# Will this change to a Trainium2 kernel pass its check?

The kernel runs 3 model parts in a row (llama1b, internvit, internlm) on the 8 cores of one Trainium2 chip. It is written with Tile and Bass and kept as a source tree under src/, which a build step joins into one file. The check builds it, runs it in the instruction-level simulator with the race detector on, and compares the outputs with a reference. The source before the change passes.

## The change

~~~diff
--- a/src/common/attention.py
+++ b/src/common/attention.py
@@ -27,7 +27,7 @@
         for a, _ in blocks(keys, P):
             flip(kit, ps[:, a : a + P], item["p"][:, a : a + P])
         item["pT"] = kit.arena.get(self.prefix + ".pT", [P, keys], BF16)
-        (kit.nc.scalar.copy if item["n"] % 5 == 4 else kit.nc.vector.tensor_copy)(item["pT"][:], ps[:])
+        (kit.nc.scalar.copy if item["n"] % 5 in (1, 4) else kit.nc.vector.tensor_copy)(item["pT"][:], ps[:])
     def product(self, item):
         h, n = item["h"], self.keys(item["i"]) // P
         for j in range(n):
@@ -38,15 +38,17 @@
         item["mix"] = kit.arena.get(self.prefix + ".mix", [P, n, 64], BF16)
         av = item["av"][:].rearrange("p (h e) -> p h e", h=n)
         kit.nc.vector.tensor_tensor(out=item["mix"][:], in0=av, in1=stat[:, 1, :n].unsqueeze(2).to_broadcast([P, n, 64]), op=ALU.mult)
-    def finish(self, item):
-        ps = self.bank(item, 1, [P, self.heads // 2, P], BF16)
+    def finish(self, item, then):
+        ps = self.bank(dict(i=then, n=item["n"]), 1, [P, self.heads // 2, P], BF16)
         for a in range(self.heads // 2):
             flip(self.kit, ps[:, a, :], item["mix"][:, 2 * a : 2 * a + 2, :].rearrange("p h e -> p (h e)"))
         self.put(item["i"], ps)
     def run(self, tiles):
         todo, items = [(i, h) for i in tiles for h in range(self.heads)], []
         last = lambda n: 0 <= n < len(todo) and todo[n][1] == self.heads - 1
-        for n in range(len(todo) + 5):
+        for n in range(len(todo) + 6):
+            if last(n - 5):
+                self.finish(items[n - 5], todo[min(n, len(todo) - 1)][0])
             if n < len(todo):
                 i, h = todo[n]
                 if h == 0:
@@ -60,6 +62,4 @@
                 self.product(items[n - 3])
             if last(n - 3):
                 self.divide(items[n - 3])
-            if last(n - 4):
-                self.finish(items[n - 4])
 
--- a/src/llama1b/load.py
+++ b/src/llama1b/load.py
@@ -1,5 +1,4 @@
 from src.common import norms
-from src.common.arena import Banks
 from src.common.base import BF16, F32, P
 from src.common.flip import flip, put
 from src.llama1b.config import D, EPS, HALF, KD, TILES
@@ -16,19 +15,15 @@
         fetch_tile(k, s, t)
 def fetch_tile(k, s, t):
     k.stream.start(s.x[t], k.ins["llama1b_x"][t * P : (t + 1) * P, :])
-def run(k, s):
-    nc, arena = k.nc, k.arena
-    banks, s.r = Banks(arena, "flip", 0, 5), arena.get("l.r", [P, 2, 8], F32)
-    s.xT = [arena.get(f"l.xT{c}", [P, KD, HALF], BF16) for c in range(2)]
-    for c in range(2):
-        if c == 0:
-            factors(k, s, c)
-        for f in range(KD):
-            ps = banks.get([P, HALF], BF16)
-            for i in range(3):
-                flip(k, ps[:, i * P : (i + 1) * P], s.x[3 * c + i][:].rearrange("t (p k) -> t k p", k=KD)[:, f, :])
-            put(k, s.xT[c][:, f, :], ps[:], s.g_a[:, f : f + 1], engine="scalar" if f % 3 == 2 else "vector")
-            yield
+def start(k, s):
+    s.r, s.xT = k.arena.get("l.r", [P, 2, 8], F32), [k.arena.get(f"l.xT{c}", [P, KD, HALF], BF16) for c in range(2)]
+def run(k, s, c, banks):
+    for f in range(KD):
+        ps = banks.get([P, HALF], BF16)
+        for i in range(3):
+            flip(k, ps[:, i * P : (i + 1) * P], s.x[3 * c + i][:].rearrange("t (p k) -> t k p", k=KD)[:, f, :])
+        put(k, s.xT[c][:, f, :], ps[:], s.g_a[:, f : f + 1], engine="scalar" if f % 3 == 2 else "vector")
+        yield
 def factors(k, s, c):
     for t in range(3 * c, 3 * c + 3):
         norms.squares(k, s.r[:, 0, t : t + 1], s.x[t][:], k.arena.get("l.junk", [P, D], BF16)[:])
--- a/src/llama1b/plan.py
+++ b/src/llama1b/plan.py
@@ -4,9 +4,9 @@
     ("l.w_o", 2 * D * 2, 8, "load", "l.up0"), ("l.w_gate0", 8 * HID, 2, "l.attn0", "l.up1"), ("l.w_up0", 8 * HID, 2, "l.attn0", "l.up1"),
     ("l.w_gate1", 8 * HID, 2, "l.attn1", "l.up1b"), ("l.w_up1", 8 * HID, 2, "l.attn1", "l.up1b"),
     ("l.w_down", 2 * D * 2, 4, "l.down0", "l.down1"),
-    ("l.x", D * 2, 3, "load", "load"), ("l.x1h", D * 2, 3, "load", "l.qkv"), ("l.junk", D * 2, 1, "load", "l.attn0"), ("l.g_raw", 32, 1, "load", "load"), ("l.g_a", 64, 1, "load", "load"), ("l.r", 64, 1, "load", "l.attn0"),
-    ("l.xT0", KD * HALF * 2, 1, "load", "l.qkv"), ("l.xT1", KD * HALF * 2, 1, "load", "l.attn0"), ("l.diag", 512, 2, "load", "l.attn0"),
-    ("l.trig", TILES * 64, 2, "load", "l.qkv"), ("l.trig4", TILES * 256, 2, "load", "l.qkv"), ("l.trigT", T * 2, 2, "load", "l.attn0"), ("l.trigR", HALF * 4, 2, "load", "l.attn0"),
+    ("l.x", D * 2, 3, "load", "load"), ("l.x1h", D * 2, 3, "load", "l.qkv"), ("l.junk", D * 2, 1, "load", "l.attn0"), ("l.g_raw", 32, 1, "load", "load"), ("l.g_a", 64, 1, "load", "l.qkv"), ("l.r", 64, 1, "load", "l.attn0"),
+    ("l.xT0", KD * HALF * 2, 1, "load", "l.qkv"), ("l.xT1", KD * HALF * 2, 1, "load", "l.attn0"), ("l.diag", 512, 3, "load", "l.attn0"),
+    ("l.trig", TILES * 64, 2, "load", "l.qkv"), ("l.trig4", TILES * 256, 2, "load", "l.qkv"), ("l.trigT", T * 2, 2, "load", "l.attn0"), ("l.trigR", HALF * 4, 4, "load", "l.attn0"),
     ("l.qb", HALF * 2, 2, "l.qkv", "l.attn0"), ("l.rot", HALF * 4, 2, "l.qkv", "l.attn0"),
     ("l.q", 2 * HALF * 2, 2, "l.qkv", "l.attn1"), ("l.k", T * 4, 1, "l.qkv", "l.attn1"), ("l.v", TILES * 128, 1, "l.qkv", "l.attn1"),
     ("l.p", T * 2, 4, "l.attn0", "l.attn1"), ("l.pT", T * 2, 3, "l.attn0", "l.attn1"), ("l.stat", 32, 4, "l.attn0", "l.attn1"), ("l.mix", 512, 2, "l.attn0", "l.attn1"),
--- a/src/llama1b/qkv.py
+++ b/src/llama1b/qkv.py
@@ -16,17 +16,17 @@
     heads = [slice(0, 64), slice(64, P)]
     parts = [([(rows, s.k[rows, h, c * HALF : (c + 1) * HALF]) for h, rows in enumerate(heads)], lambda f: s.w_kk[:, f].rearrange("p a e -> p (a e)"), 1.0)]
     parts += [([(slice(0, P), s.q[c][:, a, :])], lambda f, a=a: s.w_q[:, f, a * P : (a + 1) * P], 0.125) for a in range(2)]
-    open_turn, tables = None, None
+    extra, open_turn = prepare(k, s, c), None
     for dst, w, scale in parts:
         ps = acc.get([P, HALF])
         for f in range(KD):
             nc.tensor.matmul(ps[:], lhsT=w(f), rhs=s.xT[c][:, f, :], start=f == 0, stop=f == KD - 1)
+            if f % 3 == 1:
+                next(extra, None)
             if f == 3 and open_turn:
                 open_turn()
-            if f == 8 and not tables:
-                tables = prepare(k, s, c)
             yield
-        open_turn = turn_later(k, s, tables, dst, ps, scale, swaps)
+        open_turn = turn_later(k, s, dst, ps, scale, swaps)
     for i in range(3):
         t, ps = 3 * c + i, acc.get([P, 64])
         for n, _ in enumerate(links(k, ps[:], ((s.xT[c][:, f, i * P : (i + 1) * P], s.w_v[:, f, :]) for f in range(KD)))):
@@ -36,14 +36,18 @@
         nc.scalar.activation(out=s.v[:, t, :], in_=ps[:], func=ACT.Copy, scale=s.r[:, 1, t : t + 1])
 def prepare(k, s, c):
     if c == 0:
-        rope.tables(k, s)
-    else:
-        load.factors(k, s, c)
-    load.roots(k, s, c)
-    return rope.scaled(k, s, c)
-def turn_later(k, s, tables, dst, ps, scale, swaps):
+        yield from rope.prepare(k, s)
+        load.roots(k, s, c)
+        yield
+    yield from rope.scaled(k, s, c)
+    if c == 0:
+        yield from [None] * 4
+        load.factors(k, s, 1)
+        yield
+        load.roots(k, s, 1)
+def turn_later(k, s, dst, ps, scale, swaps):
     def go():
         swapped = swaps.get([P, HALF])
-        rope.turn(k, tables, dst, rope.swap(k, s, ps[:], scale, swapped[:]), swapped[:])
+        rope.turn(k, s.tables, dst, rope.swap(k, s, ps[:], scale, swapped[:]), swapped[:])
     return go
 
--- a/src/llama1b/rope.py
+++ b/src/llama1b/rope.py
@@ -7,32 +7,36 @@
         raw = k.arena.get("l.trig", [P, TILES, 32], BF16)
         k.nc.scalar.dma_start(out=raw[:], in_=k.ins[name].rearrange("(p t) e -> p t e", t=TILES))
         s.trig_raw.append(raw)
-def tables(k, s):
-    nc, arena, s.trig = k.nc, k.arena, []
-    for n, raw in enumerate(s.trig_raw):
-        four = arena.get("l.trig4", [P, TILES, 4, 32], BF16)
-        nc.vector.tensor_copy(four[:], raw[:].unsqueeze(2).to_broadcast([P, TILES, 4, 32]))
-        ps, flat = arena.bank(5 + n, [P, T], BF16, "trig"), arena.get("l.trigT", [P, T], BF16)
-        for t in range(TILES):
-            flip(k, ps[:, t * P : (t + 1) * P], four[:, t].rearrange("p a e -> p (a e)"))
-        nc.vector.tensor_copy(flat[:].rearrange("p (c t) -> p c t", t=TILES), ps[:].rearrange("p (t c) -> p c t", t=TILES))
-        s.trig.append(flat)
+def prepare(k, s):
+    nc, arena, s.trig, fours = k.nc, k.arena, [], []
+    for raw in s.trig_raw:
+        fours.append(arena.get("l.trig4", [P, TILES, 4, 32], BF16))
+        nc.vector.tensor_copy(fours[-1][:], raw[:].unsqueeze(2).to_broadcast([P, TILES, 4, 32]))
     s.perm = arena.get("c.perm", [P, P], BF16)
     ident, view = (x[:].rearrange("p (h s e) -> p h s e", h=2, s=2) for x in (k.consts.ident, s.perm))
     nc.vector.tensor_scalar(out=view[:, :, 0, :], in0=ident[:, :, 1, :], scalar1=-1.0, scalar2=None, op0=ALU.mult)
     nc.vector.tensor_copy(view[:, :, 1, :], ident[:, :, 0, :])
+    yield
+    for n, four in enumerate(fours):
+        ps = arena.bank(5 + n, [P, T], BF16, "trig")
+        for t in range(TILES):
+            flip(k, ps[:, t * P : (t + 1) * P], four[:, t].rearrange("p a e -> p (a e)"))
+        s.trig.append(arena.get("l.trigT", [P, T], BF16))
+        nc.scalar.copy(s.trig[-1][:].rearrange("p (c t) -> p c t", t=TILES), ps[:].rearrange("p (t c) -> p c t", t=TILES))
+    yield
 def scaled(k, s, c):
-    nc, arena, ps = k.nc, k.arena, k.arena.bank(7, [P, HALF], name="spread")
+    nc, arena, ps, diags = k.nc, k.arena, k.arena.bank(7, [P, HALF], name="spread"), []
     for i in range(3):
-        diag = arena.get("l.diag", [P, P], F32)
-        nc.vector.tensor_scalar(out=diag[:], in0=k.consts.identf[:], scalar1=s.r[:, 1, 3 * c + i : 3 * c + i + 1], scalar2=None, op0=ALU.mult)
+        diags.append(arena.get("l.diag", [P, P], F32))
+        nc.vector.tensor_scalar(out=diags[i][:], in0=k.consts.identf[:], scalar1=s.r[:, 1, 3 * c + i : 3 * c + i + 1], scalar2=None, op0=ALU.mult)
+    yield
+    for i, diag in enumerate(diags):
         nc.tensor.matmul(ps[:, i * P : (i + 1) * P], lhsT=k.consts.onesf[:], rhs=diag[:], start=True, stop=True)
-    out = []
+    s.tables = []
     for flat in s.trig:
-        table = arena.get("l.trigR", [P, HALF], F32)
-        nc.vector.tensor_tensor(out=table[:], in0=flat[:, c * HALF : (c + 1) * HALF], in1=ps[:], op=ALU.mult)
-        out.append(table)
-    return out
+        s.tables.append(arena.get("l.trigR", [P, HALF], F32))
+        nc.vector.tensor_tensor(out=s.tables[-1][:], in0=flat[:, c * HALF : (c + 1) * HALF], in1=ps[:], op=ALU.mult)
+    yield
 def swap(k, s, src, scale, ps):
     flat = k.arena.get("l.qb", [P, HALF], BF16)
     k.nc.scalar.mul(flat[:], src, scale)
--- a/src/schedule.py
+++ b/src/schedule.py
@@ -38,10 +38,12 @@
     k.warm.run(7, 16)
     k.consts = consts.Consts(k)
     k.consts.fetch_vectors(k)
-    drain(load.run(k, s))
+    load.start(k, s)
+    load.factors(k, s, 0)
+    drain(load.run(k, s, 0, Banks(k.arena, "flip", 0, 5)))
     enter("l.qkv")
     qkv.start(k, s)
-    drain(qkv.run(k, s, 0, 0))
+    weave(qkv.run(k, s, 0, 0), load.run(k, s, 1, Banks(k.arena, "flip", 3, 2)), 0.25, 24)
     enter("l.attn0")
     weights.up(k, s, 0)
     oproj.residual(k, s)
@@ -52,10 +54,10 @@
         weave(attention, qkv.run(k, s, 1, 5), 8, 0, 12)
         enter("l.attn1")
         weights.up(k, s, 1)
-        advance(attention, 5)
+        advance(attention, 6)
         attend.send(x, s, 0)
     with opened(k, oproj.landing(k, s, 0), 4) as x:
-        weave(attention, oproj.run(k, s, 0, x, 6), 6, 3, 11)
+        weave(attention, oproj.run(k, s, 0, x, 6), 7, 2, 9)
     with opened(k, [attend.dst(s, 1)]) as x:
         drain(attention)
         attend.send(x, s, 1)
@@ -113,10 +115,10 @@
     v_oproj.start(k, v)
     attention = v_attend.run(k, v)
     with opened(k, [v.mixA[0][:]]) as x:
-        advance(attention, 9)
+        advance(attention, 10)
         v_attend.send(x, v, 0)
     with opened(k, v_norm.landing(k, v, 0)) as x:
-        weave(attention, v_oproj.run(k, v, 0, x0, 6), 8, 2, 5)
+        weave(attention, v_oproj.run(k, v, 0, x0, 6), 8, 1, 4)
         drain(v_norm.run(k, v, 0, v.x1, "internvit_g_m", "internvit_b_m", 6, x))
     with opened(k, [v.mixA[1][:]]) as x:
         drain(attention)
~~~

## Review

The change moves the x transposes of half 1 and the rope tables into generators woven with the projections. Which order of phases and weaves does src/schedule.py hold?

~~~text
$ cat -n src/schedule.py | sed -n '1,75p'
1	from contextlib import ExitStack
2	from types import SimpleNamespace
3	from concourse import mybir
4	from src.common import collect, consts
5	from src.common.arena import Arena, Banks
6	from src.common.base import BF16, P
7	from src.common.exchange import opened
8	from src.common.stream import Stream
9	from src.common.warm import Warmer
10	from src.common.order import advance, drain, weave
11	from src.internlm import down as m_down
12	from src.internlm import norm as m_norm
13	from src.internlm import plan as m_plan
14	from src.internlm import up as m_up
15	from src.internlm import weights as m_weights
16	from src.internvit import attend as v_attend
17	from src.internvit import down as v_down
18	from src.internvit import norm as v_norm
19	from src.internvit import oproj as v_oproj
20	from src.internvit import plan as v_plan
21	from src.internvit import qkv as v_qkv
22	from src.internvit import up as v_up
23	from src.internvit import weights as v_weights
24	from src.internvit.config import KH, N
25	from src.llama1b import attend, down, load, oproj, plan, qkv, rope, up, weights
26	from src.llama1b.config import WIDE, place
27	ORDER = "load l.qkv l.attn0 l.attn1 l.up0 l.down0 l.up1 l.up1b l.down1 v.qkv v.attn v.oproj v.up v.down m.up m.down end".split()
28	IN_ORDER = {mybir.EngineType.PE, mybir.EngineType.Activation, mybir.EngineType.DVE, mybir.EngineType.Pool, mybir.EngineType.SP}
29	def llama_attention(k, s):
30	    enter, s.hA, s.hid, s.x1, s.recv, s.send = k.arena.enter, [], [], [], {}, {}
31	    load.fetch(k, s)
32	    weights.qkv(k, s)
33	    load.fetch_rest(k, s)
34	    s.w_gate, s.w_up = [], []
35	    weights.o(k, s)
36	    rope.fetch(k, s)
37	    k.warm = Warmer(k)
38	    k.warm.run(7, 16)
39	    k.consts = consts.Consts(k)
40	    k.consts.fetch_vectors(k)
41	    drain(load.run(k, s))
42	    enter("l.qkv")
43	    qkv.start(k, s)
44	    drain(qkv.run(k, s, 0, 0))
45	    enter("l.attn0")
46	    weights.up(k, s, 0)
47	    oproj.residual(k, s)
48	    k.consts.vectors(k, 3)
49	    attend.start(k, s)
50	    attention = attend.run(k, s)
51	    with opened(k, [attend.dst(s, 0)]) as x:
52	        weave(attention, qkv.run(k, s, 1, 5), 8, 0, 12)
53	        enter("l.attn1")
54	        weights.up(k, s, 1)
55	        advance(attention, 5)
56	        attend.send(x, s, 0)
57	    with opened(k, oproj.landing(k, s, 0), 4) as x:
58	        weave(attention, oproj.run(k, s, 0, x, 6), 6, 3, 11)
59	    with opened(k, [attend.dst(s, 1)]) as x:
60	        drain(attention)
61	        attend.send(x, s, 1)
62	def llama_mlp(k, s, v, m):
63	    enter = k.arena.enter
64	    enter("l.up0")
65	    ups = up.run(k, s, 0)
66	    with opened(k, oproj.landing(k, s, 1), 4) as x:
67	        advance(ups, 96)
68	        o = oproj.run(k, s, 1, x, 6)
69	        advance(o, 32)
70	        weave(ups, o, 0.1, 0, 60)
71	    enter("l.down0")
72	    weights.down(k, s)
73	    with opened(k, down.landing(k, s, 0, 0)) as x:
74	        drain(ups, down.share(k, s, 0, 0, Banks(k.arena, "y", 0, 4)))
75	        down.send(x, s, 0, 0)
~~~

The phases run load, l.qkv, l.attn0, l.attn1, and Banks is imported in schedule.py at line 5. How do weave, advance and drain step generators, and what does the fourth argument mean?

~~~text
$ cat -n src/common/order.py | sed -n '1,60p'
1	def drain(*stages):
2	    for stage in stages:
3	        for _ in stage:
4	            pass
5	def advance(stage, steps):
6	    for _ in range(steps):
7	        next(stage, None)
8	def weave(main, side, rate, skip=0, steps=10**6):
9	    due = 0.0
10	    for n in range(steps):
11	        if next(main, main) is main:
12	            break
13	        due += rate if n >= skip else 0
14	        while due >= 1:
15	            due -= 1
16	            next(side, None)
17	    drain(side)
~~~

weave steps the side generator from step skip on and drains it at the end. How does the arena place tensors and banks?

~~~text
$ cat -n src/common/arena.py | sed -n '1,80p'
1	from random import Random
2	from src.common.base import F32, size_of
3	LIMIT = 207 * 1024
4	ALIGN = 64
5	BANK = 2048
6	def up(n):
7	    return -(-n // ALIGN) * ALIGN
8	def fit(rows, at):
9	    placed, where, top = [], {}, 0
10	    for name, size, copies, first, last in rows:
11	        total, a, b = up(size) * copies, at[first], at[last]
12	        offset = 0
13	        for lo, hi in sorted((o, o + n) for o, n, c, d in placed if not (d < a or b < c)):
14	            if offset + total <= lo:
15	                break
16	            offset = max(offset, hi)
17	        placed.append((offset, total, a, b))
18	        where[name] = (offset, up(size), copies)
19	        top = max(top, offset + total)
20	    return where, top
21	def pack(rows, order):
22	    at = {stage: i for i, stage in enumerate(order)}
23	    dice = Random(1)
24	    for n in range(2000):
25	        key = lambda r: -up(r[1]) * r[2] * (1 if n == 0 else dice.uniform(0.4, 1) * (1 + n % 3 * (at[r[4]] - at[r[3]])))
26	        where, top = fit(sorted(rows, key=key), at)
27	        if top <= LIMIT:
28	            return where
29	    live = {s: sum(up(r[1]) * r[2] for r in rows if at[r[3]] <= at[s] <= at[r[4]]) for s in order}
30	    raise AssertionError(f"the buffers do not fit; bytes live in each stage: {live}")
31	class Arena:
32	    def __init__(self, tc, stack, rows, order):
33	        self.where, self.order, self.now = pack(rows, order), order, 0
34	        self.life = {name: (order.index(first), order.index(last)) for name, _, _, first, last in rows}
35	        self.sbuf = stack.enter_context(tc.sbuf_pool(name="arena", bufs=1))
36	        self.psum = stack.enter_context(tc.psum_pool(name="banks", bufs=1))
37	        self.turn = {}
38	    def enter(self, stage):
39	        self.now = self.order.index(stage)
40	    def get(self, name, shape, dtype):
41	        first, last = self.life[name]
42	        assert first <= self.now <= last, f"{name} in stage {self.order[self.now]}"
43	        offset, size, copies = self.where[name]
44	        n = self.turn[name] = self.turn.get(name, -1) + 1
45	        free = size_of(dtype)
46	        for d in shape[1:]:
47	            free *= d
48	        assert free <= size, f"{name}: {free} > {size} bytes"
49	        return self.sbuf.tile(list(shape), dtype, offset=offset + n % copies * size, name=name.replace(".", "_"))
50	    def bank(self, first, shape, dtype=F32, name="bank"):
51	        return self.psum.tile(list(shape), dtype, offset=first * BANK, name=name)
52	class Banks:
53	    def __init__(self, arena, name, first, count, width=1):
54	        self.arena, self.name, self.width = arena, name, width
55	        self.starts, self.n = list(range(first, first + count, width)), 0
56	    def get(self, shape, dtype=F32):
57	        start = self.starts[self.n % len(self.starts)]
58	        self.n += 1
59	        return self.arena.bank(start, shape, dtype, self.name)
~~~

The arena rotates copies, and pack must fit 207*1024 bytes. What life ranges and sizes do the llama1b rows hold?

~~~text
$ cat -n src/llama1b/plan.py | sed -n '1,40p'
1	from src.llama1b.config import COLS, D, HALF, HID, KD, KH, T, TILES, WIDE
2	PLAN = [
3	    ("l.w_q", KD * COLS * 2, 1, "load", "l.attn0"), ("l.w_k", KD * 128, 1, "load", "l.qkv"), ("l.w_kk", KD * 256, 1, "l.qkv", "l.attn0"), ("l.w_v", KD * 128, 1, "load", "l.attn0"),
4	    ("l.w_o", 2 * D * 2, 8, "load", "l.up0"), ("l.w_gate0", 8 * HID, 2, "l.attn0", "l.up1"), ("l.w_up0", 8 * HID, 2, "l.attn0", "l.up1"),
5	    ("l.w_gate1", 8 * HID, 2, "l.attn1", "l.up1b"), ("l.w_up1", 8 * HID, 2, "l.attn1", "l.up1b"),
6	    ("l.w_down", 2 * D * 2, 4, "l.down0", "l.down1"),
7	    ("l.x", D * 2, 3, "load", "load"), ("l.x1h", D * 2, 3, "load", "l.qkv"), ("l.junk", D * 2, 1, "load", "l.attn0"), ("l.g_raw", 32, 1, "load", "load"), ("l.g_a", 64, 1, "load", "load"), ("l.r", 64, 1, "load", "l.attn0"),
8	    ("l.xT0", KD * HALF * 2, 1, "load", "l.qkv"), ("l.xT1", KD * HALF * 2, 1, "load", "l.attn0"), ("l.diag", 512, 2, "load", "l.attn0"),
9	    ("l.trig", TILES * 64, 2, "load", "l.qkv"), ("l.trig4", TILES * 256, 2, "load", "l.qkv"), ("l.trigT", T * 2, 2, "load", "l.attn0"), ("l.trigR", HALF * 4, 2, "load", "l.attn0"),
10	    ("l.qb", HALF * 2, 2, "l.qkv", "l.attn0"), ("l.rot", HALF * 4, 2, "l.qkv", "l.attn0"),
11	    ("l.q", 2 * HALF * 2, 2, "l.qkv", "l.attn1"), ("l.k", T * 4, 1, "l.qkv", "l.attn1"), ("l.v", TILES * 128, 1, "l.qkv", "l.attn1"),
12	    ("l.p", T * 2, 4, "l.attn0", "l.attn1"), ("l.pT", T * 2, 3, "l.attn0", "l.attn1"), ("l.stat", 32, 4, "l.attn0", "l.attn1"), ("l.mix", 512, 2, "l.attn0", "l.attn1"),
13	    ("l.mixT", 2 * HALF * 2, 2, "l.attn0", "l.attn1"), ("l.mixO", 2 * (2 * HALF + 16), 2, "l.attn0", "l.up0"), ("l.res", WIDE * 2, 2, "l.attn0", "l.up0"),
14	    ("l.x1", WIDE * 4, 2, "l.attn1", "v.oproj"), ("l.g_m", WIDE * 2, 2, "l.attn0", "l.up0"), ("l.h", WIDE * 2, 1, "l.attn1", "l.up0"), ("l.hT", KD * 48 * 2, 2, "l.attn1", "l.up0"),
15	    ("l.sq", WIDE, 1, "l.attn1", "l.up0"), ("l.hA0", 4 * HALF * 2, 4, "l.attn1", "l.down0"), ("l.hA1", 4 * HALF * 2, 4, "l.up0", "l.up1b"),
16	    ("l.g", HALF * 4, 3, "l.up0", "l.up1b"), ("l.hid0", KH * HALF * 2, 1, "l.up0", "l.down1"), ("l.hid1", KH * HALF * 2, 1, "l.up1", "l.down1"),
17	    ("l.send", 3 * WIDE * 2, 2, "l.down0", "v.qkv"), ("l.recv", 3 * WIDE * 2, 2, "l.down0", "v.oproj"), ("l.y0", WIDE * 2, 1, "l.up1", "end"), ("l.y1", WIDE * 2, 1, "v.oproj", "end"),
18	]
~~~

Where does qkv take its PSUM banks, and how many steps does it yield?

~~~text
$ cat -n src/llama1b/qkv.py | sed -n '1,60p'
1	from src.common.arena import Banks
2	from src.common.base import ACT, BF16, P
3	from src.common.matmul import links
4	from src.llama1b import load, rope
5	from src.llama1b.config import HALF, KD, T, TILES
6	def start(k, s):
7	    arena = k.arena
8	    s.q = [arena.get("l.q", [P, 2, HALF], BF16) for _ in range(2)]
9	    s.k, s.v = arena.get("l.k", [P, 2, T], BF16), arena.get("l.v", [P, TILES, 64], BF16)
10	    for h in range(2):
11	        k.nc.gpsimd.memset(s.k[64 - 64 * h : 128 - 64 * h, h, :], 0.0)
12	    s.w_kk = arena.get("l.w_kk", [P, KD, 2, 64], BF16)
13	    k.nc.vector.tensor_copy(s.w_kk[:], s.w_k[:].unsqueeze(2).to_broadcast([P, KD, 2, 64]))
14	def run(k, s, c, banks):
15	    nc, acc, swaps = k.nc, Banks(k.arena, "qkv", banks, 2), Banks(k.arena, "swap", banks + 2, 1)
16	    heads = [slice(0, 64), slice(64, P)]
17	    parts = [([(rows, s.k[rows, h, c * HALF : (c + 1) * HALF]) for h, rows in enumerate(heads)], lambda f: s.w_kk[:, f].rearrange("p a e -> p (a e)"), 1.0)]
18	    parts += [([(slice(0, P), s.q[c][:, a, :])], lambda f, a=a: s.w_q[:, f, a * P : (a + 1) * P], 0.125) for a in range(2)]
19	    open_turn, tables = None, None
20	    for dst, w, scale in parts:
21	        ps = acc.get([P, HALF])
22	        for f in range(KD):
23	            nc.tensor.matmul(ps[:], lhsT=w(f), rhs=s.xT[c][:, f, :], start=f == 0, stop=f == KD - 1)
24	            if f == 3 and open_turn:
25	                open_turn()
26	            if f == 8 and not tables:
27	                tables = prepare(k, s, c)
28	            yield
29	        open_turn = turn_later(k, s, tables, dst, ps, scale, swaps)
30	    for i in range(3):
31	        t, ps = 3 * c + i, acc.get([P, 64])
32	        for n, _ in enumerate(links(k, ps[:], ((s.xT[c][:, f, i * P : (i + 1) * P], s.w_v[:, f, :]) for f in range(KD)))):
33	            if i == 0 and n == 7:
34	                open_turn()
35	            yield
36	        nc.scalar.activation(out=s.v[:, t, :], in_=ps[:], func=ACT.Copy, scale=s.r[:, 1, t : t + 1])
37	def prepare(k, s, c):
38	    if c == 0:
39	        rope.tables(k, s)
40	    else:
41	        load.factors(k, s, c)
42	    load.roots(k, s, c)
43	    return rope.scaled(k, s, c)
44	def turn_later(k, s, tables, dst, ps, scale, swaps):
45	    def go():
46	        swapped = swaps.get([P, HALF])
47	        rope.turn(k, tables, dst, rope.swap(k, s, ps[:], scale, swapped[:]), swapped[:])
48	    return go
~~~

Which engines and banks does rope.py use for its tables and its swap?

~~~text
$ cat -n src/llama1b/rope.py | sed -n '1,60p'
1	from src.common.base import ALU, BF16, F32, P
2	from src.common.flip import flip
3	from src.llama1b.config import HALF, T, TILES
4	def fetch(k, s):
5	    s.trig_raw = []
6	    for name in ("llama1b_cos", "llama1b_sin"):
7	        raw = k.arena.get("l.trig", [P, TILES, 32], BF16)
8	        k.nc.scalar.dma_start(out=raw[:], in_=k.ins[name].rearrange("(p t) e -> p t e", t=TILES))
9	        s.trig_raw.append(raw)
10	def tables(k, s):
11	    nc, arena, s.trig = k.nc, k.arena, []
12	    for n, raw in enumerate(s.trig_raw):
13	        four = arena.get("l.trig4", [P, TILES, 4, 32], BF16)
14	        nc.vector.tensor_copy(four[:], raw[:].unsqueeze(2).to_broadcast([P, TILES, 4, 32]))
15	        ps, flat = arena.bank(5 + n, [P, T], BF16, "trig"), arena.get("l.trigT", [P, T], BF16)
16	        for t in range(TILES):
17	            flip(k, ps[:, t * P : (t + 1) * P], four[:, t].rearrange("p a e -> p (a e)"))
18	        nc.vector.tensor_copy(flat[:].rearrange("p (c t) -> p c t", t=TILES), ps[:].rearrange("p (t c) -> p c t", t=TILES))
19	        s.trig.append(flat)
20	    s.perm = arena.get("c.perm", [P, P], BF16)
21	    ident, view = (x[:].rearrange("p (h s e) -> p h s e", h=2, s=2) for x in (k.consts.ident, s.perm))
22	    nc.vector.tensor_scalar(out=view[:, :, 0, :], in0=ident[:, :, 1, :], scalar1=-1.0, scalar2=None, op0=ALU.mult)
23	    nc.vector.tensor_copy(view[:, :, 1, :], ident[:, :, 0, :])
24	def scaled(k, s, c):
25	    nc, arena, ps = k.nc, k.arena, k.arena.bank(7, [P, HALF], name="spread")
26	    for i in range(3):
27	        diag = arena.get("l.diag", [P, P], F32)
28	        nc.vector.tensor_scalar(out=diag[:], in0=k.consts.identf[:], scalar1=s.r[:, 1, 3 * c + i : 3 * c + i + 1], scalar2=None, op0=ALU.mult)
29	        nc.tensor.matmul(ps[:, i * P : (i + 1) * P], lhsT=k.consts.onesf[:], rhs=diag[:], start=True, stop=True)
30	    out = []
31	    for flat in s.trig:
32	        table = arena.get("l.trigR", [P, HALF], F32)
33	        nc.vector.tensor_tensor(out=table[:], in0=flat[:, c * HALF : (c + 1) * HALF], in1=ps[:], op=ALU.mult)
34	        out.append(table)
35	    return out
36	def swap(k, s, src, scale, ps):
37	    flat = k.arena.get("l.qb", [P, HALF], BF16)
38	    k.nc.scalar.mul(flat[:], src, scale)
39	    k.nc.tensor.matmul(ps, lhsT=s.perm[:], rhs=flat[:], start=True, stop=True)
40	    return flat
41	def turn(k, tables, dsts, flat, ps):
42	    (cos, sin), shape = tables, [P, HALF]
43	    a, b = k.arena.get("l.rot", shape, F32), k.arena.get("l.rot", shape, F32)
44	    k.nc.vector.tensor_tensor(out=a[:], in0=flat[:], in1=cos[:], op=ALU.mult)
45	    k.nc.vector.tensor_tensor(out=b[:], in0=ps, in1=sin[:], op=ALU.mult)
46	    for rows, dst in dsts:
47	        k.nc.vector.tensor_tensor(out=dst, in0=a[rows, :], in1=b[rows, :], op=ALU.add)
~~~

Which tiles of load.py are written before l.qkv, and by which engine?

~~~text
$ cat -n src/llama1b/load.py | sed -n '1,50p'
1	from src.common import norms
2	from src.common.arena import Banks
3	from src.common.base import BF16, F32, P
4	from src.common.flip import flip, put
5	from src.llama1b.config import D, EPS, HALF, KD, TILES
6	def fetch(k, s):
7	    nc, arena = k.nc, k.arena
8	    s.x = [arena.get("l.x" if t < 3 else "l.x1h", [P, D], BF16) for t in range(TILES)]
9	    for t in range(3):
10	        fetch_tile(k, s, t)
11	    raw, s.g_a = arena.get("l.g_raw", [P, KD], BF16), arena.get("l.g_a", [P, KD], F32)
12	    nc.scalar.dma_start(out=raw[:], in_=k.ins["llama1b_g_a"].rearrange("(p k) -> p k", k=KD))
13	    nc.vector.tensor_copy(s.g_a[:], raw[:])
14	def fetch_rest(k, s):
15	    for t in range(3, TILES):
16	        fetch_tile(k, s, t)
17	def fetch_tile(k, s, t):
18	    k.stream.start(s.x[t], k.ins["llama1b_x"][t * P : (t + 1) * P, :])
19	def run(k, s):
20	    nc, arena = k.nc, k.arena
21	    banks, s.r = Banks(arena, "flip", 0, 5), arena.get("l.r", [P, 2, 8], F32)
22	    s.xT = [arena.get(f"l.xT{c}", [P, KD, HALF], BF16) for c in range(2)]
23	    for c in range(2):
24	        if c == 0:
25	            factors(k, s, c)
26	        for f in range(KD):
27	            ps = banks.get([P, HALF], BF16)
28	            for i in range(3):
29	                flip(k, ps[:, i * P : (i + 1) * P], s.x[3 * c + i][:].rearrange("t (p k) -> t k p", k=KD)[:, f, :])
30	            put(k, s.xT[c][:, f, :], ps[:], s.g_a[:, f : f + 1], engine="scalar" if f % 3 == 2 else "vector")
31	            yield
32	def factors(k, s, c):
33	    for t in range(3 * c, 3 * c + 3):
34	        norms.squares(k, s.r[:, 0, t : t + 1], s.x[t][:], k.arena.get("l.junk", [P, D], BF16)[:])
35	def roots(k, s, c):
36	    norms.inverse_root(k, s.r[:, 1, 3 * c : 3 * c + 3], s.r[:, 0, 3 * c : 3 * c + 3], D, EPS)
~~~

Which banks and order does the attention pipeline use before the change?

~~~text
$ cat -n src/common/attention.py | sed -n '1,70p'
1	from src.common.base import ACT, ALU, BF16, F32, P, X, blocks
2	from src.common.flip import flip
3	class Attention:
4	    def __init__(self, k, prefix, heads, tiles, q, key, v, put, causal, banks):
5	        self.kit, self.prefix, self.heads, self.tiles, self.q, self.k, self.v, self.put, self.causal, self.banks = k, prefix, heads, tiles, q, key, v, put, causal, banks
6	    def bank(self, item, which, shape, dtype=F32):
7	        of = self.banks(item["i"])[which]
8	        return self.kit.arena.bank(of[item["n"] % len(of)], shape, dtype, ("s", "pT", "av")[which])
9	    def keys(self, i):
10	        return (i + 1) * P if self.causal else self.tiles * P
11	    def score(self, item):
12	        kit, i, h = self.kit, item["i"], item["h"]
13	        nc, mm, c, q, keys = kit.nc, kit.nc.tensor.matmul, kit.consts, self.q(h, i), self.keys(i)
14	        s, full = self.bank(item, 0, [P, -(-keys // 512) * 512]), keys - P if self.causal else keys
15	        for a, n in blocks(full, 512):
16	            mm(s[:, a : a + n], lhsT=q, rhs=self.k(h, a, a + n), start=True, stop=True)
17	        if self.causal:
18	            mm(s[:, full:keys], lhsT=q, rhs=self.k(h, full, keys), start=True, stop=False)
19	            mm(s[:, full:keys], lhsT=c.ident[:], rhs=c.mask[:], start=False, stop=True)
20	        top, total = item["stat"][:, 0, h : h + 1], item["stat"][:, 1, h : h + 1]
21	        nc.vector.tensor_reduce(out=top, in_=s[:, :keys], op=ALU.max, axis=X, negate=True)
22	        item["p"] = kit.arena.get(self.prefix + ".p", [P, keys], BF16)
23	        nc.scalar.activation(out=item["p"][:], in_=s[:, :keys], func=ACT.Exp, bias=top, accum_out=total)
24	    def turn(self, item):
25	        kit, keys = self.kit, self.keys(item["i"])
26	        ps = self.bank(item, 1, [P, keys], BF16)
27	        for a, _ in blocks(keys, P):
28	            flip(kit, ps[:, a : a + P], item["p"][:, a : a + P])
29	        item["pT"] = kit.arena.get(self.prefix + ".pT", [P, keys], BF16)
30	        (kit.nc.scalar.copy if item["n"] % 5 == 4 else kit.nc.vector.tensor_copy)(item["pT"][:], ps[:])
31	    def product(self, item):
32	        h, n = item["h"], self.keys(item["i"]) // P
33	        for j in range(n):
34	            self.kit.nc.tensor.matmul(item["av"][:, h * 64 : h * 64 + 64], lhsT=item["pT"][:, j * P : (j + 1) * P], rhs=self.v(h, j), start=j == 0, stop=j == n - 1)
35	    def divide(self, item):
36	        kit, n, stat = self.kit, self.heads, item["stat"]
37	        kit.nc.vector.reciprocal(stat[:, 1, :n], stat[:, 1, :n])
38	        item["mix"] = kit.arena.get(self.prefix + ".mix", [P, n, 64], BF16)
39	        av = item["av"][:].rearrange("p (h e) -> p h e", h=n)
40	        kit.nc.vector.tensor_tensor(out=item["mix"][:], in0=av, in1=stat[:, 1, :n].unsqueeze(2).to_broadcast([P, n, 64]), op=ALU.mult)
41	    def finish(self, item):
42	        ps = self.bank(item, 1, [P, self.heads // 2, P], BF16)
43	        for a in range(self.heads // 2):
44	            flip(self.kit, ps[:, a, :], item["mix"][:, 2 * a : 2 * a + 2, :].rearrange("p h e -> p (h e)"))
45	        self.put(item["i"], ps)
46	    def run(self, tiles):
47	        todo, items = [(i, h) for i in tiles for h in range(self.heads)], []
48	        last = lambda n: 0 <= n < len(todo) and todo[n][1] == self.heads - 1
49	        for n in range(len(todo) + 5):
50	            if n < len(todo):
51	                i, h = todo[n]
52	                if h == 0:
53	                    shared = dict(stat=self.kit.arena.get(self.prefix + ".stat", [P, 2, 4], F32), av=self.bank(dict(i=i, n=i), 2, [P, self.heads * 64]))
54	                items.append(dict(i=i, h=h, n=n, **shared))
55	                self.score(items[n])
56	            yield
57	            if 2 <= n < len(todo) + 2:
58	                self.turn(items[n - 2])
59	            if 3 <= n < len(todo) + 3:
60	                self.product(items[n - 3])
61	            if last(n - 3):
62	                self.divide(items[n - 3])
63	            if last(n - 4):
64	                self.finish(items[n - 4])
~~~

Which banks and key counts does the llama attention give to that pipeline?

~~~text
$ cat -n src/llama1b/attend.py | sed -n '1,60p'
1	from src.common import owners
2	from src.common.attention import Attention
3	from src.common.base import BF16, CORES, P
4	from src.llama1b.config import HALF, HEADS, TILES
5	def start(k, s):
6	    nc, arena = k.nc, k.arena
7	    s.mixT = [arena.get("l.mixT", [P, CORES, 2, owners.OWN], BF16) for _ in range(2)]
8	    s.mixO = [arena.get("l.mixO", [P, 2 * HALF + owners.RUN], BF16) for _ in range(2)]
9	    for mix in s.mixO:
10	        nc.gpsimd.memset(mix[:, 2 * HALF :], 0.0)
11	def run(k, s):
12	    nc = k.nc
13	    def put(i, ps):
14	        j = i % 3 * owners.RUN
15	        for a in range(2):
16	            nc.scalar.copy(s.mixT[i // 3][:, :, a, j : j + owners.RUN], ps[:, a, :].rearrange("p (r i) -> p r i", i=owners.RUN))
17	    banks = lambda i: ((0, 2), (1, 3) if i < 4 else (4,), (4,) if i < 3 else (5,))
18	    q = lambda h, i: s.q[i // 3][:, h // 2, i % 3 * P : (i % 3 + 1) * P]
19	    return Attention(k, "l", HEADS, TILES, q, lambda h, a, b: s.k[:, h % 2, a:b], lambda h, j: s.v[:, j, :], put, True, banks).run(range(TILES))
20	def dst(s, half):
21	    return s.mixO[half][:, : 2 * HALF].rearrange("p (r m) -> p r m", r=CORES)
22	def send(x, s, half):
23	    x.scatter((dst(s, half), s.mixT[half][:].rearrange("p s a m -> p s (a m)"), "R p S m -> S p R m"))
~~~

Hazards to settle: SBUF fit and neighbours of l.trigR, l.diag, l.g_a; banks 3 and 4 of the woven flips against those of qkv; bank 4 given to finish; s.tables and s.r order; mixT completeness at send. What does the second attention user, internvit, give as banks?

~~~text
$ cat -n src/internvit/attend.py | sed -n '1,60p'
1	from src.common.attention import Attention
2	from src.common.base import BF16, CORES, P
3	from src.internvit.config import FIRST, HEADS, OWN, ROW, TILES
4	def pieces(i):
5	    group = 0 if i < 2 else 1
6	    at, end, width, out = i * P, (i + 1) * P, OWN[group], []
7	    while at < end:
8	        r, done = divmod(at - FIRST[group], width)
9	        room = end - at
10	        owners, w = (room // width, width) if done == 0 and room >= width else (1, min(width - done, room))
11	        out.append((at - i * P, w, owners, r, ROW[group] + done))
12	        at += owners * w
13	    return out
14	def start(k, s):
15	    nc, arena = k.nc, k.arena
16	    s.mixT = [arena.get("v.mixT", [P, CORES, 64], BF16) for _ in range(2)]
17	    s.mixA = [arena.get("v.mixA", [P, CORES, 64], BF16) for _ in range(2)]
18	    for mix in s.mixT:
19	        nc.gpsimd.memset(mix[:], 0.0)
20	def run(k, s):
21	    nc, half = k.nc, lambda h: slice(h * 64, h * 64 + 64)
22	    def put(i, ps):
23	        for at, width, owners, r, row in pieces(i):
24	            dst = s.mixT[0 if i < 2 else 1][:, r : r + owners, row : row + width]
25	            nc.scalar.copy(dst, ps[:, 0, at : at + owners * width].rearrange("p (r m) -> p r m", r=owners))
26	    banks = lambda i: ((0, 2), (4,), (5,))
27	    q = lambda h, i: s.q[:, i * P : (i + 1) * P]
28	    return Attention(k, "v", HEADS, TILES, q, lambda h, a, b: s.k[:, h, a:b], lambda h, j: s.v[:, j, half(h)], put, False, banks).run(range(TILES))
29	def send(x, s, group):
30	    x.scatter((s.mixA[group][:], s.mixT[group][:], "R p S m -> S p R m"))
~~~

Which constants of the config files fix the sizes of the plan rows and the head and tile counts?

~~~text
$ grep -rnE '^[A-Z][A-Z_0-9, ]* = ' src
src/internvit/down.py:4:ROWS = {1: (0, 0, 32), 2: (0, 32, 64), 3: (1, 64, 128)}
src/internvit/config.py:2:NAME = "internvit"
src/internvit/config.py:3:D = 1024
src/internvit/config.py:4:TILES = 5
src/internvit/config.py:5:N = TILES * 128
src/internvit/config.py:6:FIRST, COUNT, GROUP_TILES = (0, 256), (256, 384), (2, 3)
src/internvit/config.py:7:ROW, OWN = (16, 0), (32, 48)
src/internvit/config.py:8:KD = D // 128
src/internvit/config.py:9:HEADS = 2
src/internvit/config.py:10:HID = 512
src/internvit/config.py:11:KH = HID // 128
src/internvit/config.py:12:EPS = 1e-6
src/internvit/config.py:13:SHARDS = {
src/internvit/plan.py:2:PLAN = [
src/schedule.py:27:ORDER = "load l.qkv l.attn0 l.attn1 l.up0 l.down0 l.up1 l.up1b l.down1 v.qkv v.attn v.oproj v.up v.down m.up m.down end".split()
src/schedule.py:28:IN_ORDER = {mybir.EngineType.PE, mybir.EngineType.Activation, mybir.EngineType.DVE, mybir.EngineType.Pool, mybir.EngineType.SP}
src/internlm/config.py:2:NAME = "internlm"
src/internlm/config.py:3:N, D = 96, 2048
src/internlm/config.py:4:KD = D // 128
src/internlm/config.py:5:HID = 1024
src/internlm/config.py:6:KH = HID // 128
src/internlm/config.py:7:COLS = 256
src/internlm/config.py:8:EPS = 1e-6
src/internlm/config.py:9:SHARDS = {"internlm_w_gate": (None, EIGHT), "internlm_w_up": (None, EIGHT), "internlm_w_down": (EIGHT, None)}
src/internlm/plan.py:2:PLAN = [
src/common/owners.py:2:RUN = 16
src/common/owners.py:3:HALF_TILES = 3
src/common/owners.py:4:OWN = RUN * HALF_TILES
src/common/owners.py:5:FOLD = 64
src/common/base.py:2:BF16, F32 = mybir.dt.bfloat16, mybir.dt.float32
src/common/base.py:3:ACT, ALU = mybir.ActivationFunctionType, mybir.AluOpType
src/common/base.py:4:X = mybir.AxisListType.X
src/common/base.py:5:P = 128
src/common/base.py:6:CORES = 8
src/common/base.py:7:GROUP = [list(range(CORES))]
src/common/base.py:8:EIGHT = ("core_a", "core_b", "hbm")
src/common/arena.py:3:LIMIT = 207 * 1024
src/common/arena.py:4:ALIGN = 64
src/common/arena.py:5:BANK = 2048
src/common/stream.py:2:RING = 32
(63 lines in all)
~~~

internvit has 2 heads, 5 tiles and banks (0, 2), (4,), (5,); its tile 1 finish falls at n = 2*1+1+5 = 8, inside the 10 steps. What HID, COLS and WIDE does llama1b hold?

~~~text
$ grep -rnE = src/llama1b/config.py
2:NAME = "llama1b"
3:T, D = 768, 2048
4:TILES = T // 128
5:KD = D // 128
6:HEADS = 4
7:COLS = 256
8:HID = 1024
9:KH = HID // 128
10:HALF = 384
11:WIDE = 1024
12:PARTS = [slice(f, f + 4) for f in range(0, KD, 4)]
13:EPS = 1e-6
14:SHARDS = {
19:    return half if block == 0 else 1 - half
~~~

HID is 1024 and WIDE 1024. Prepare's calls 1 to 11 fit in 15, flips use banks 3 and 4 while qkv uses 0 to 2, 5, 6, 7; mixT[0] is complete at n = 16. The exact SBUF packing stays open. Does the changed kernel pass the check?

## Verdict

1. The change weaves half 1's flips into qkv, splits the table preparation into steps and moves finish from the end of one loop index to the head of the next, within the same generator step. Before, half 1's flips were drained ahead of qkv; now the weave places them.
2. Banks: flips use 3 and 4; qkv half 0 uses 0, 1, 2, with 5, 6, 7 for tables. Half 1's spread on bank 7 is read at f=4 of part 0, before the first swap there. Closed.
3. Finish: tile 2 falls at n=16 with then=4, bank 4. Its av tile there was divided at n=14; turn 18 follows. Tiles 0 and 1 take bank 3; tiles 3, 4, 5 take bank 4. Closed.
4. Send: mixT[0] is complete at n=16, within 12+6 steps; in internvit at n=8, within 10. Closed.
5. Tables: prepare needs 11 calls of 15; s.tables is set at f=13 of part 0, first used at f=3 of part 1. Roots for half 1 come at call 11. Closed.
6. Lives: l.g_a and l.x1h last through l.qkv, three diags have three copies, l.mix has two, each finished before reuse. Closed.
7. The risk that weighs most is SBUF packing: l.diag and l.trigR add 512+3072 bytes up to l.attn0. The limit is 211968, but the packing was not worked out; a fit is likely. The handshake against earlier tenants of l.mixO also stays open, likely harmless.

Forecast: passes.

## The check

~~~text
tile_stack_llama1b_internvit_internlm.py: 40 modules, 1161 lines
Relative error of output 0 in the simulator: 4.107e-03
Relative error of output 1 in the simulator: 5.169e-03
Relative error of output 2 in the simulator: 6.528e-03
1 passed
~~~

## What the pass rests on

The check passed, with relative errors 4.107e-03, 5.169e-03 and 6.528e-03, so the packing fits. The step count before attend.send is a choice that safety rests on, as it was before the change. With 12 + 4 = 16 steps the run stops at the yield of n = 15, while tile 2's finish is item 11, at n = 16. How does the kernel then fail?

The count of attention steps before attend.send(x, s, 0) guards that all three tiles of s.mixT[0] are written. Tile 2's last item is 11, and finish now runs at n = 11 + 5 = 16, ahead of that step's yield, so 17 steps are needed: 12 from the weave and at least 5 more. With 4 more, the scatter reads the columns j = 2 * 16 on of s.mixT[0] before put has written them.

~~~diff
--- a/src/schedule.py
+++ b/src/schedule.py
@@ -54,7 +54,7 @@
         weave(attention, qkv.run(k, s, 1, 5), 8, 0, 12)
         enter("l.attn1")
         weights.up(k, s, 1)
-        advance(attention, 6)
+        advance(attention, 4)
         attend.send(x, s, 0)
     with opened(k, oproj.landing(k, s, 0), 4) as x:
         weave(attention, oproj.run(k, s, 0, x, 6), 7, 2, 9)
~~~

The build should succeed, and the simulator should stop at the scatter's read of s.mixT[0], whose tile 2 columns are unwritten, with a message of uninitialized or potentially conflicting bytes.

~~~text
tile_stack_llama1b_internvit_internlm.py: 40 modules, 1161 lines
E   concourse.bass_interp.WorkerFailure: Worker process crashed during simulation: 2 (exit code 1)
E   Worker 2 raised RuntimeError: Attempt to read data for sbuf tensor l_mixT_653 (id: 80) accessed memory that's partially uninitialized [len(self.mem_ids) = 324]
E   caused by RuntimeError: in instruction I-1055: OpDebugInfo(OpDebugInfoData { op_name: None, tensorizer_id: None, filename: Some("tile_stack_llama1b_internvit_internlm.py"), lineno: Some(86), bass_funcname: Some("common_exchange__Exchange._send"), kernel_name: Some("test_tile_stack_llama1b_internvit_internlm:timed_kernel"), 
1 failed
~~~

## Why

In src/common/attention.py the changed finish runs for item n - 5 ahead of the yield. Tile 2 of llama1b ends with item 11, so its put into s.mixT[0] comes at n = 16, on the 17th step; the old finish, after the yield of n = 15, fell on that step too. src/schedule.py took 12 + 5 = 17 steps before attend.send(x, s, 0) and now takes 18. The changed kernel passed; with 12 + 4 = 16 steps, worker 2 stopped on a partially uninitialized read of l_mixT_653 in Exchange._send. That run varies the step count alone; banks, packing, woven flips and table order were not isolated. To carry away: the kernel passed where tile 2's put into s.mixT[0] preceded the send, after 17 or 18 steps, and failed where the send came after 16.

Read before the verdict: src/schedule.py:1-75, src/common/order.py:1-60, src/common/arena.py:1-80, src/llama1b/plan.py:1-40, src/llama1b/qkv.py:1-60, src/llama1b/rope.py:1-60, src/llama1b/load.py:1-50, src/common/attention.py:1-70, src/llama1b/attend.py:1-60, src/internvit/attend.py:1-60.
